# Will this change to a Trainium2 kernel pass its check?

The kernel runs 3 model parts in a row (dino, conformer, roberta) on the 8 cores of one Trainium2 chip. It is written with Tile and Bass and kept as a source tree under src/, which a build step joins into one file. The check builds it, runs it in the instruction-level simulator with the race detector on, and compares the outputs with a reference. The source before the change passes.

## The change

~~~diff
--- a/src/dino/attention.py
+++ b/src/dino/attention.py
@@ -10,7 +10,7 @@
 NOWNED = CORES // 2
 V2_FROM = 2
 WO_UNITS = (4, 6, 8, 10, 12, 14, 16, 23, 26, 27, 28, 29)
-TURN_A = (3, 4)
+TURN_A = 3
 def normalize(k, sec, safe, groups, read_all_first):
     nc, ats, at = k.nc, [], 0
     for acc, _, _ in groups:
@@ -104,13 +104,15 @@
                 next(pair_normal)
             if u == n_pair + 1:
                 next(pair_normal, None)
-            if u - n_pair in TURN_A:
+            if u - n_pair == TURN_A:
                 sec.pe.reach(sec.mixed, 4)
-                peer = u - n_pair == TURN_A[1]
-                mixA_job = turn_mix(k, sec, pair_mix, P, peer, k.mixA, k.bias_qkv[:, BIAS_V01 : BIAS_V01 + 1])
+                bias = k.bias_qkv[:, BIAS_V01 : BIAS_V01 + 1]
+                for peer in (False, True):
+                    mixA_job = turn_mix(k, sec, pair_mix, P, peer, k.mixA, bias, k.acc_ps[:, 1, :] if peer else None)
         use_unit(k, sec, len(units) - 1, units[-1])
         assert next(todo, "over") == "over"
         sec.pe.reach(sec.read, 4)
+        sec.pe.reach(sec.stored, mixA_job)
         k.pe.warm(5, k.acc_ps[:, 1, :])
         sec.dve.reach(sec.used, len(units))
         for _ in normalize(k, sec, k.safe[:, 2:3], head2_groups(k), False):
~~~

## Review

The change makes both turn_mix calls in the loop step of unit n_pair+3 and gives the second call a slice of acc_ps. What does turn_mix in attention.py look like before the change?

~~~text
$ cat -n src/dino/attention.py | sed -n '1,80p'
1	import concourse.bass as bass
2	from src.common.base import ALU, BF16, CORES, P
3	from src.common.evacuate import copy
4	from src.common.softmax import divide
5	from src.dino.config import BIAS_V01, BIAS_V2, CHUNKS, E, NT, TE, TH, TL, VW, chunk_at
6	from src.dino.guard import exact_attention
7	from src.dino.plan import score_tiles
8	from src.dino.scores import HEAD2_BANKS, exp_unit, head2_units, pair_units, score_unit, use_unit
9	from src.dino.side_jobs import Section, jobs, scale_wo
10	NOWNED = CORES // 2
11	V2_FROM = 2
12	WO_UNITS = (4, 6, 8, 10, 12, 14, 16, 23, 26, 27, 28, 29)
13	TURN_A = (3, 4)
14	def normalize(k, sec, safe, groups, read_all_first):
15	    nc, ats, at = k.nc, [], 0
16	    for acc, _, _ in groups:
17	        nc.vector.reciprocal(k.inv[:, at : at + acc.shape[1]], acc[:, :, E])
18	        ats.append(at)
19	        at += acc.shape[1]
20	    nc.vector.drain()
21	    def read(at, acc, mix):
22	        sec.read.mark(divide(nc, mix, acc[:, :, 0:E], k.inv[:, at : at + acc.shape[1]], safe))
23	    def add(mix, exact):
24	        sec.mixed.mark(nc.vector.tensor_tensor(out=mix, in0=mix, in1=exact, op=ALU.add))
25	    if read_all_first:
26	        for at, (acc, mix, _) in zip(ats, groups):
27	            read(at, acc, mix)
28	        yield
29	        nc.vector.drain()
30	        for _, mix, exact in groups:
31	            add(mix, exact)
32	        return
33	    for at, (acc, mix, exact) in zip(ats, groups):
34	        read(at, acc, mix)
35	        nc.vector.drain()
36	        add(mix, exact)
37	        yield
38	def turn_mix(k, sec, src, m, peer, dst, bias, own_bank=None):
39	    nc = k.nc
40	    blocks = dst[:].rearrange("q (b two t) -> q b two t", two=2, t=TL)
41	    turned = (k.side_ps[:] if own_bank is None else own_bank).bitcast(BF16)
42	    side = k.peer_side if peer else k.own_side
43	    def matmuls():
44	        for c, (first, n) in enumerate(CHUNKS):
45	            at = chunk_at(c, peer)
46	            i, rows = at.start // P, slice(at.start % P, at.start % P + n)
47	            k.pe.transpose(turned[0:m, first : first + n], src(i)[rows], rows)
48	        return k.pe.last
49	    def store():
50	        out = blocks[:, :, bass.ds(side, 1), :].rearrange("q b o t -> q (b o) t")
51	        for at, tokens in ((0, P), (TH - E, TE)):
52	            part = slice(0, P) if tokens == P else slice(P, TL)
53	            source = turned[0:m, at : at + NOWNED * tokens].rearrange("q (b t) -> q b t", t=tokens)
54	            last = nc.vector.tensor_scalar_add(out[:, :, part], source, bias)
55	        return last
56	    return sec.side.run(matmuls, store, own_bank is not None)
57	def acc_group(k, bank, c, n, mix, exact):
58	    src = k.acc_ps[:, bank, c * VW : (c + n) * VW].rearrange("p (i c) -> p i c", c=VW)
59	    return src, mix, k.mix_exact[:, exact : exact + n, :]
60	def pair_groups(k):
61	    groups = []
62	    for a, n in ((0, 6), (12, 6), (6, 3), (9, 3)):
63	        h, i = divmod(a, NT)
64	        groups.append(acc_group(k, a // 6, a % 6, n, k.mix[:, i : i + n, h, :], a))
65	    return groups
66	def head2_groups(k):
67	    parts = ((0, 5), (5, NT - 5))
68	    return [acc_group(k, b, 0, n, k.mix[:, i : i + n, 2, :], 2 * NT + i) for b, (i, n) in zip(HEAD2_BANKS, parts)]
69	def attention(k):
70	    score_tiles(k)
71	    exact_attention(k)
72	    section(k)
73	    k.exchange.all_to_all("mixA", k.gotA[:], k.mixA[:], "R p (S t) -> S p R t")
74	    k.exchange.all_to_all("mixB", k.gotB[0:E], k.mixB[:], "R p (S t) -> S p R t")
75	    k.got_all = copy(k.nc, False, k.gotB[E:P, 0::2, :], k.gotB[0:E, 1::2, :])
76	def section(k):
77	    sec, done = Section(k), {}
78	    pair, head2 = pair_units(k), head2_units(k)
79	    units, n_pair = pair + head2, len(pair)
80	    pair_mix = lambda i: k.mix[:, i, 0:2, :].rearrange("p h e -> p (h e)")
~~~

Lines 56 and 64 show that turn_mix passes own_bank is not None as the third argument of sec.side.run and that pair head groups occupy acc_ps banks a // 6, so banks 0, 2 and 1, 1. What does the section loop do around unit n_pair+3, and how are the head2 units ordered there?

~~~text
$ cat -n src/dino/attention.py | sed -n '76,140p'
76	def section(k):
77	    sec, done = Section(k), {}
78	    pair, head2 = pair_units(k), head2_units(k)
79	    units, n_pair = pair + head2, len(pair)
80	    pair_mix = lambda i: k.mix[:, i, 0:2, :].rearrange("p h e -> p (h e)")
81	    head_mix = lambda i: k.mix[:, i, 2, :]
82	    with k.tc.tile_critical(name="attention", done=done):
83	        todo = jobs(k, sec)
84	        score_unit(k, sec, 0, units[0])
85	        score_unit(k, sec, 1, units[1])
86	        next(todo)
87	        for u, unit in enumerate(units):
88	            exp_unit(k, sec, u, unit)
89	            sec.pe.reach(sec.exps, u + 1)
90	            if u + 2 < len(units):
91	                score_unit(k, sec, u + 2, units[u + 2])
92	            if u % 2 or u >= n_pair - V2_FROM:
93	                next(todo, None)
94	            if u in WO_UNITS:
95	                sec.scaled.mark(scale_wo(k, WO_UNITS.index(u)))
96	            if u < n_pair:
97	                use_unit(k, sec, u, unit)
98	            elif u > n_pair:
99	                sec.pe.reach(sec.read, 2)
100	                use_unit(k, sec, u - 1, units[u - 1])
101	            if u == n_pair - 1:
102	                sec.dve.reach(sec.used, n_pair)
103	                pair_normal = normalize(k, sec, k.safe[:, 3:4], pair_groups(k), True)
104	                next(pair_normal)
105	            if u == n_pair + 1:
106	                next(pair_normal, None)
107	            if u - n_pair in TURN_A:
108	                sec.pe.reach(sec.mixed, 4)
109	                peer = u - n_pair == TURN_A[1]
110	                mixA_job = turn_mix(k, sec, pair_mix, P, peer, k.mixA, k.bias_qkv[:, BIAS_V01 : BIAS_V01 + 1])
111	        use_unit(k, sec, len(units) - 1, units[-1])
112	        assert next(todo, "over") == "over"
113	        sec.pe.reach(sec.read, 4)
114	        k.pe.warm(5, k.acc_ps[:, 1, :])
115	        sec.dve.reach(sec.used, len(units))
116	        for _ in normalize(k, sec, k.safe[:, 2:3], head2_groups(k), False):
117	            pass
118	        bias = k.bias_qkv[0:E, BIAS_V2 : BIAS_V2 + 1]
119	        for peer in (False, True):
120	            sec.pe.reach(sec.mixed, 5 + peer)
121	            turn_mix(k, sec, head_mix, E, peer, k.mixB, bias, k.acc_ps[:, 1, :] if peer else None)
122	        nu = len(units)
123	        def finished(count, n, *tiles):
124	            done.setdefault((count.sem, n), []).extend(t[:] for t in tiles)
125	        vectors = k.vectors
126	        finished(sec.exps, nu, *k.score_ps, *k.exp_ring, k.scale)
127	        finished(sec.scores, n_pair, k.q01, k.k01)
128	        finished(sec.scores, nu, k.qk2, k.kq2)
129	        finished(sec.used, nu, k.v)
130	        finished(sec.filled, sec.last_v, k.w_qkv, k.h, k.weight("own_x").whole(), vectors.rows)
131	        finished(sec.filled, sec.side.n, k.consts.zeros)
132	        finished(sec.stored, sec.last_v, vectors.cols, k.bo_ls, k.x2)
133	        finished(sec.stored, mixA_job, k.mixA)
134	        finished(sec.stored, sec.side.n, k.mixB, k.mix, k.side_ps, k.acc_ps, k.consts.ident, k.bias_qkv)
135	        finished(sec.read, sec.read.n)
136	        finished(sec.scaled, sec.scaled.n, *(t for n in ("w_o_a", "w_o_b", "ls_a") for t in k.weight(n).tiles))
137	        finished(sec.mixed, sec.mixed.n, k.inv, k.mix_exact, k.safe)
~~~

Line 9 of attention.py imports Section from src/dino/side_jobs.py. Where does Section.side.run come from?

~~~text
$ cat -n src/dino/side_jobs.py | sed -n '1,80p'
1	from src.common.base import ALU, BF16, P, spread_inner
2	from src.common.evacuate import copy
3	from src.common.order import SideJobs, Waits
4	from src.dino.config import COL_V, E, G, H, KT, NC, NT, TG, V_FIRST
5	from src.dino.params import vec
6	from src.dino.plan import output_weight
7	V2_LATE = (5, 6, 7, 8)
8	class Section:
9	    def __init__(self, k):
10	        count = k.m.counters.count
11	        self.scores = count("scores")
12	        self.exps = count("exps")
13	        self.used = count("used")
14	        self.filled = count("filled")
15	        self.stored = count("stored")
16	        self.read = count("read")
17	        self.mixed = count("mixed")
18	        self.scaled = count("scaled")
19	        self.pe, self.act, self.dve = (Waits(e) for e in (k.nc.tensor, k.nc.scalar, k.nc.vector))
20	        self.side = SideJobs(self.pe, self.dve, self.filled, self.stored)
21	        self.v_job = {(t, h): 0 for t in range(V_FIRST) for h in range(H)}
22	def project_v(k, sec, t, h0, n):
23	    bank, cols = k.side_ps, slice(COL_V + h0 * E, COL_V + (h0 + n) * E)
24	    last_c = NC - 1
25	    if t < last_c:
26	        parts = [(slice(0, P), k.h_own[t])]
27	    elif t > last_c:
28	        parts = [(slice(0, P), k.h_peer[t - NC])]
29	    else:
30	        parts = [(slice(0, E), k.h_own[last_c]), (slice(E, P), k.h_peer[last_c])]
31	    def matmuls():
32	        for j in range(KT):
33	            for rows, h in parts:
34	                k.pe.mm(bank[rows, 0 : n * E], h[:, j, :], k.w_qkv[:, j, cols], j == 0, j == KT - 1)
35	        return k.pe.last
36	    out = k.v[:, t, h0 : h0 + n, 0:E]
37	    store = lambda: copy(k.nc, False, out, bank[:, 0 : n * E].rearrange("p (h e) -> p h e", e=E))
38	    job = sec.side.run(matmuls, store)
39	    sec.v_job.update({(t, h): job for h in range(h0, h0 + n)})
40	def turn_vectors(k, sec):
41	    bank = k.side_ps[:].bitcast(BF16).unsqueeze(1)
42	    sec.side.run(lambda: k.vectors.turn(k.pe, bank), lambda: k.vectors.store(k.nc, bank))
43	def turn_own_x(k, sec):
44	    nc, own_x = k.nc, k.weight("own_x").whole()
45	    for g in range(G):
46	        turned = k.side_ps[:].bitcast(BF16)[:, 0 : KT * TG].rearrange("p (m t) -> p m t", t=TG)
47	        rows = lambda m: own_x[:, g, m * P : (m + 1) * P]
48	        def store():
49	            if g == 0:
50	                nc.vector.drain()
51	                nc.vector.tensor_mul(k.bo_ls[:], vec(k, "b_o", 0, KT), vec(k, "ls_a", 0, KT))
52	                nc.vector.drain()
53	            out = k.x2[:, :, g * TG : (g + 1) * TG]
54	            return nc.vector.tensor_tensor(out=out, in0=turned, in1=spread_inner(k.bo_ls[:], TG), op=ALU.add)
55	        sec.side.run(lambda: k.pe.transpose_tiles(lambda m: turned[:, m, :], rows, range(KT)), store)
56	        yield
57	def scale_wo(k, s):
58	    w = output_weight(k, s)
59	    return k.nc.vector.tensor_tensor(out=w, in0=w, in1=k.weight("ls_a").at(0), op=ALU.mult)
60	def jobs(k, sec):
61	    for t in range(V_FIRST, NT):
62	        project_v(k, sec, t, 0, 2 if t in V2_LATE else H)
63	        yield
64	    turn_vectors(k, sec)
65	    yield
66	    yield from turn_own_x(k, sec)
67	    for t in V2_LATE:
68	        project_v(k, sec, t, 2, 1)
69	        yield
70	    sec.last_v = sec.side.n
~~~

Line 8 of attention.py imports the units and use_unit from src/dino/scores.py. Which acc_ps bank and which bytes does each head2 unit write, and with which start flags?

~~~text
$ cat -n src/dino/scores.py | sed -n '1,80p'
1	from src.common.base import P
2	from src.common.softmax import exp_rows
3	from src.dino.config import E, NT, VW
4	from src.dino.plan import RING, UB
5	NB = NT * NT
6	HEAD2_BANKS = (0, 2)
7	def block_runs(b0, b1):
8	    runs, b = [], b0
9	    while b < b1:
10	        j, i = divmod(b, NT)
11	        n = min(b1 - b, NT - i)
12	        runs.append((j, i * P, n * P, (b - b0) * P))
13	        b += n
14	    return runs
15	class Unit:
16	    def __init__(self, streams, heads, acc, fresh):
17	        self.streams, self.heads, self.acc, self.fresh = streams, heads, acc, fresh
18	def pair_units(k):
19	    acc_ap = lambda a: k.acc_ps[:, a // 6, (a % 6) * VW : (a % 6 + 1) * VW]
20	    acc = lambda half, i: ((half * NT + i) // 6, acc_ap(half * NT + i))
21	    fresh = {0, 1, 2}
22	    return [Unit([(k.k01, k.q01, b, min(b + UB, NB))] * 2, (0, 1), acc, fresh) for b in range(0, NB, UB)]
23	def head2_units(k):
24	    bank = lambda i: HEAD2_BANKS[i // 5]
25	    acc = lambda half, i: (bank(i), k.acc_ps[:, bank(i), (i % 5) * VW : (i % 5 + 1) * VW])
26	    n, fresh, units = (NB + 1) // 2, set(HEAD2_BANKS), []
27	    for b in range(0, n, UB):
28	        streams = [(k.kq2, k.qk2, b, min(b + UB, n))]
29	        if n + b < NB:
30	            streams.append((k.qk2, k.kq2, n + b, min(n + b + UB, NB)))
31	        units.append(Unit(streams, (2, 2), acc, fresh))
32	    return units
33	def score_unit(k, sec, u, unit):
34	    s = k.score_ps[u % 2]
35	    sec.pe.reach(sec.exps, u - 1)
36	    todo = [block_runs(b0, b1) for _, _, b0, b1 in unit.streams]
37	    for r in range(max(map(len, todo))):
38	        for half, runs in enumerate(todo):
39	            if r < len(runs):
40	                keys, queries, _, _ = unit.streams[half]
41	                rows = slice(half * E, (half + 1) * E)
42	                j, q0, n, off = runs[r]
43	                k.pe.mm(s[:, half, off : off + n], keys[rows, j * P : (j + 1) * P], queries[rows, q0 : q0 + n], True, True)
44	    sec.scores.mark(k.pe.last)
45	def exp_unit(k, sec, u, unit):
46	    s, e = k.score_ps[u % 2], k.exp_ring[u % RING]
47	    sec.act.reach(sec.scores, u + 1)
48	    sec.act.reach(sec.used, u + 1 - RING)
49	    n = [(b1 - b0) * P for _, _, b0, b1 in unit.streams]
50	    if n[0] == n[-1] and len(n) == 2:
51	        out, in_ = e[:, :, 0 : n[0]], s[:, :, 0 : n[0]]
52	    else:
53	        assert len(n) == 1
54	        out, in_ = e[:, 0, 0 : n[0]], s[:, 0, 0 : n[0]]
55	    scale = k.scale[:, 1:2] if unit.heads[0] < 2 else k.scale[:, 0:1]
56	    sec.exps.mark(exp_rows(k.nc, out, in_, scale=scale))
57	def use_unit(k, sec, u, unit):
58	    e = k.exp_ring[u % RING]
59	    sec.pe.reach(sec.exps, u + 1)
60	    for half, (_, _, b0, b1) in enumerate(unit.streams):
61	        for b in range(b0, b1):
62	            (j, i), h = divmod(b, NT), unit.heads[half]
63	            sec.pe.reach(sec.stored, sec.v_job[j, h])
64	            bank, out = unit.acc(half, i)
65	            block = e[:, half, (b - b0) * P : (b - b0 + 1) * P]
66	            k.pe.mm(out, block, k.v[:, j, h, :], bank in unit.fresh, j == NT - 1, skip_group_check=True)
67	            unit.fresh.discard(bank)
68	    sec.used.mark(k.pe.last)
~~~

The lines showed bank 1 of acc_ps outside HEAD2_BANKS (0, 2), so head2 units leave it alone, and every side job goes through SideJobs of src/common/order.py. Hazards to decide: the transposes overwriting bank 1 before normalize read it, the third argument skipping a wait on the side bank, the PE warm-up at line 114 overwriting bank 1, and PE or DVE blocking. What do run and reach wait for?

~~~text
$ cat -n src/common/order.py | sed -n '1,80p'
1	from concourse import mybir
2	def raw(inst):
3	    return inst if isinstance(inst, mybir.Instruction) else inst.ins
4	def follow(tc, later, earlier, reason):
5	    info = mybir.DependencyInfo(mybir.DependencyClass.Sync, mybir.DependencyReason.DATA)
6	    tc.add_manual_dep(raw(later), raw(earlier).name, info, reason=reason)
7	def independent(tc, later, earlier, reason):
8	    tc.declare_no_dep(raw(later), raw(earlier).name, reason=reason)
9	class Disjoint:
10	    def __init__(self, tc, reason):
11	        self.tc, self.reason, self.members = tc, reason, []
12	    def add(self, inst):
13	        for earlier in self.members:
14	            independent(self.tc, inst, earlier, self.reason)
15	        self.members.append(inst)
16	        return inst
17	class Counters:
18	    def __init__(self, tc):
19	        self.tc, self.sems = tc, {}
20	    def sem(self, name):
21	        if name not in self.sems:
22	            self.sems[name] = self.tc.alloc_semaphore(name)
23	        return self.sems[name]
24	    def count(self, name):
25	        return Count(self.sem(name))
26	class Count:
27	    def __init__(self, sem):
28	        self.sem, self.n = sem, 0
29	    def mark(self, inst):
30	        inst.then_inc(self.sem, 1)
31	        self.n += 1
32	        return self.n
33	class Waits:
34	    def __init__(self, engine):
35	        self.engine, self.seen = engine, {}
36	    def reach(self, count, n):
37	        if n > self.seen.get(count, 0):
38	            self.engine.wait_ge(count.sem, n)
39	            self.seen[count] = n
40	class SideJobs:
41	    def __init__(self, pe, dve, filled, stored):
42	        self.pe, self.dve, self.filled, self.stored, self.n = pe, dve, filled, stored, 0
43	    def run(self, matmuls, store, own_bank=False):
44	        if not own_bank:
45	            self.pe.reach(self.stored, self.n)
46	        self.filled.mark(matmuls())
47	        self.n += 1
48	        self.dve.reach(self.filled, self.n)
49	        self.stored.mark(store())
50	        return self.n
~~~

Lines 43 to 50 of order.py show that own_bank skips the PE wait on stored before the matmuls, while DVE still waits on filled before the store. So bank 1 relies on mixed reaching 4 and on the new reach. Where are warm, mm, transpose and last of the PE wrapper defined?

~~~text
$ grep -rnE 'def (warm|mm|transpose|last|transpose_tiles|divide|copy|tensor_scalar_add|bank|turn)\b|self\.last\b|\.warm\(' src
src/dino/attention.py:114:        k.pe.warm(5, k.acc_ps[:, 1, :])
src/dino/ln1.py:50:    def turn(self):
src/dino/ln1.py:76:    k.pe.warm(WARM, bank("q01")[:])
src/dino/ln1.py:79:    k.pe.warm(2, bank("q01")[:])
src/common/sums.py:13:    def mm(self, i, k, last=False):
src/common/evacuate.py:2:def copy(nc, on_act, out, in_):
src/common/turn.py:18:    def turn(self, ks, bank):
src/common/turn.py:25:    def copy(self, first, on_act, out):
src/common/arena.py:37:        self.at, self.size, self.first, self.last = arena.plan[name]
src/common/arena.py:98:    def bank(self, name, shape, dtype=F32, place=None):
src/common/stream.py:29:        self.last = [i - RING for i in range(RING)]
src/common/stream.py:63:        i = self.last.index(n - depth) if n - depth in self.last else self.last.index(min(self.last))
src/common/stream.py:64:        self.last[i] = n
src/common/machine.py:35:    def bank(self, name, shape=(P, BANK), dtype=F32, place=None):
src/common/vectors.py:22:    def turn(self, pe, bank):
src/common/pe.py:5:        self.last = None
src/common/pe.py:6:    def mm(self, out, lhsT, rhs, start, stop, **how):
src/common/pe.py:7:        self.last = self.nc.tensor.matmul(out, lhsT=lhsT, rhs=rhs, start=start, stop=stop, **how)
src/common/pe.py:8:        return self.last
src/common/pe.py:12:        return self.last
src/common/pe.py:13:    def transpose(self, out, in_, rows=None):
src/common/pe.py:15:        self.last = self.nc.tensor.transpose(out, in_, self.consts.ident[rows, rows])
src/common/pe.py:16:        return self.last
src/common/pe.py:17:    def transpose_tiles(self, out_of, in_of, ks, rows=None):
src/common/pe.py:20:        return self.last
src/common/pe.py:21:    def warm(self, n, acc):
src/common/pe.py:25:        return self.last
src/common/softmax.py:7:def divide(nc, out, acc, inv, safe=None):
src/roberta/norm.py:40:    def transpose(self, part):
src/roberta/config.py:21:    def bank(self, shape, dtype=F32, n=1):
src/roberta/config.py:23:    def warm(self, n):
src/roberta/config.py:25:        self.pe.warm(n, ps[:])
src/roberta/steps.py:52:warm = lambda n: lambda s: s.k.warm(n)
src/roberta/attention.py:89:    def divide(self, X, g):
src/conformer/project.py:16:    def turn(self, heads, n, raw):
src/conformer/attend.py:29:    def turn(self, j):
src/conformer/attend.py:105:    return c.pe.warm(n, c.psum1("warm")[:])
~~~

The last lines named src/common/pe.py lines 5 to 25 as the place of mm, transpose and warm. What do warm and transpose write, on which partitions, and with which flags on the bank?

~~~text
$ cat -n src/common/pe.py | sed -n '1,30p'
1	from src.common.base import P
2	class Pe:
3	    def __init__(self, nc, consts):
4	        self.nc, self.consts = nc, consts
5	        self.last = None
6	    def mm(self, out, lhsT, rhs, start, stop, **how):
7	        self.last = self.nc.tensor.matmul(out, lhsT=lhsT, rhs=rhs, start=start, stop=stop, **how)
8	        return self.last
9	    def sum(self, out, lhsT_of, rhs_of, ks, start=True, stop=True, **how):
10	        for k in ks:
11	            self.mm(out, lhsT_of(k), rhs_of(k), start and k == ks[0], stop and k == ks[-1], **how)
12	        return self.last
13	    def transpose(self, out, in_, rows=None):
14	        rows = rows or slice(0, in_.shape[0])
15	        self.last = self.nc.tensor.transpose(out, in_, self.consts.ident[rows, rows])
16	        return self.last
17	    def transpose_tiles(self, out_of, in_of, ks, rows=None):
18	        for k in ks:
19	            self.transpose(out_of(k), in_of(k), rows)
20	        return self.last
21	    def warm(self, n, acc):
22	        zeros = self.consts.zeros
23	        for _ in range(n):
24	            self.mm(acc, zeros[:, 0:P], zeros[:], True, True)
25	        return self.last
~~~

The grep named line 7 of src/common/softmax.py as divide, which normalize marks read on. Which engine reads the accumulators in divide, and does the returned instruction come last of them?

~~~text
$ cat -n src/common/softmax.py | sed -n '1,30p'
1	from src.common.base import ACTF, ALU, AXIS_X, F32, P
2	def row_extreme(nc, out, scores, op=ALU.max, negate=False):
3	    return nc.vector.tensor_reduce(out=out, in_=scores, axis=AXIS_X, op=op, negate=negate)
4	def exp_rows(nc, out, scores, shift=None, scale=1.0, total=None):
5	    how = {} if total is None else {"accum_out": total}
6	    return nc.scalar.activation(out, scores, ACTF.Exp, bias=0.0 if shift is None else shift, scale=scale, **how)
7	def divide(nc, out, acc, inv, safe=None):
8	    inv = inv.unsqueeze(2).to_broadcast([inv.shape[0], inv.shape[1], acc.shape[2]])
9	    if safe is None:
10	        return nc.vector.tensor_tensor(out=out, in0=acc, in1=inv, op=ALU.mult)
11	    return nc.vector.scalar_tensor_tensor(out=out, in0=acc, scalar=safe, in1=inv, op0=ALU.mult, op1=ALU.mult)
12	class RowSoftmax:
13	    def __init__(self, layer, area, scores, scale, bufs=(3, 3, 2)):
14	        self.nc, self.scores, self.scale = layer.nc, scores, scale
15	        self.column = lambda name, i: area.tile([P, 1], F32, name=name, bufs=bufs[i])
16	    def find_extreme(self):
17	        top = self.column("top", 0)
18	        row_extreme(self.nc, top[:], self.scores, ALU.max if self.scale > 0 else ALU.min)
19	        self.shift = top
20	        if self.scale != -1.0:
21	            self.shift = self.column("shift", 0)
22	            self.nc.vector.tensor_scalar_mul(self.shift[:], top[:], -self.scale)
23	    def exp(self, out):
24	        self.total = self.column("total", 1)
25	        exp_rows(self.nc, out, self.scores, self.shift[:], self.scale, self.total[:])
26	    def invert(self):
27	        self.inv = self.column("inv", 2)
28	        self.nc.vector.reciprocal(self.inv[:], self.total[:])
~~~

Line 7 of attention.py imports score_tiles from src/dino/plan.py. Do acc_ps and side_ps lie in separate PSUM banks from the score tiles, and what sizes are the units and the ring?

~~~text
$ cat -n src/dino/plan.py | sed -n '1,80p'
1	import concourse.bass as bass
2	from src.common.arena import Banks, Span
3	from src.common.base import BF16, CORES, F32, P
4	from src.common.exchange import Block
5	from src.common.stream import Weight, row_pieces
6	from src.dino.config import (
7	    D, DR, E, FC, FT, G, H, HD, KT, NC, NDR, NFC, NT, ONWARD_CHUNKS, OUT_CHUNKS, PART_TILES, T, TE, TG, TL, VW,
8	    chunk_row,
9	)
10	STAGES = ("ln1", "attention", "oproj", "ln2", "gate_up", "down", "hand_over")
11	AREAS = {
12	    "dino.keep": Span(2048, 8192, "ln1", "hand_over"),
13	    "dino.early": Span(10240, 49152, "ln1", "ln2"),
14	    "dino.last_w": Span(10240, 12288, "gate_up", "hand_over"),
15	    "dino.att": Span(59392, 75104, "ln1", "attention"),
16	    "dino.ln1": Span(134496, 29120, "ln1", "ln1"),
17	    "dino.exps": Span(134496, 12288, "attention", "attention"),
18	    "dino.exact": Span(146784, 16832, "attention", "attention"),
19	    "dino.squares": Span(163616, 6912, "ln1", "ln1"),
20	    "dino.x2": Span(163616, 6912, "attention", "gate_up"),
21	    "dino.exact_more": Span(170528, 5440, "attention", "attention"),
22	    "dino.late": Span(59392, 32768, "oproj", "hand_over"),
23	    "dino.late_w": Span(104960, 49152, "oproj", "gate_up"),
24	    "dino.ln2": Span(154112, 8960, "oproj", "gate_up"),
25	    "dino.rows": Span(154112, 4096, "down", "hand_over"),
26	    "dino.w_o": Span(175968, 36864, "ln1", "oproj"),
27	    "dino.down_w": Span(175968, 36864, "ln2", "hand_over"),
28	}
29	W_SLOT = KT * FC * 2
30	MLP_BANKS = {f"b{i}": Banks(i) for i in range(8)}
31	BANKS = {
32	    "ln1": {
33	        **{f"turned{i}": Banks(i) for i in range(2)},
34	        **{name: Banks(2 + 2 * i, places=2) for i, name in enumerate(("q01", "k01", "qk2"))},
35	    },
36	    "attention": {"score0": Banks(0, 2), "score1": Banks(2, 2), "acc": Banks(4, 3), "side": Banks(7)},
37	    **dict.fromkeys(("oproj", "ln2", "gate_up"), MLP_BANKS),
38	    "down": {"down": Banks(2, places=5), "turned": Banks(0, places=2)},
39	    "hand_over": {
40	        "turned": Banks(0, places=2), "late": Banks(2, places=2), "one": Banks(4, places=2), "own_up": Banks(6, 2),
41	    },
42	}
43	RING = 6
44	UB = 4
45	FIRST_BLOCK = Block(*(f"chunk{c}" for c in range(NC)), "mixA", "mixB")
46	SECOND_BLOCK = Block(
47	    *(f"h2_{g}" for g in range(G)), *(f"part{i}" for i in range(KT // PART_TILES)), "part_sent", "rows", "rows_sent",
48	)
49	def keep_tiles(k):
50	    area = k.area("keep")
51	    k.gotA = area.tile([P, 8, TL], BF16, name="gotA")
52	    k.gotB = area.tile([P, 8, TL], BF16, name="gotB")
53	    k.bias_qkv = area.tile([P, 5], F32, name="bias_qkv")
54	def attention_tiles(k):
55	    area = k.area("att")
56	    k.h = area.tile([P, NT, KT, P], BF16, name="h")
57	    half = k.h[:, NC - 1, :, :].rearrange("p (two j) n -> p two (j n)", two=2)
58	    half = [half[:, i, :].rearrange("p (j n) -> p j n", n=E) for i in range(2)]
59	    k.h_own = [k.h[:, c, :, :] for c in range(NC - 1)] + [half[0]]
60	    k.h_peer = [k.h[:, NC + c, :, :] for c in range(NC - 1)] + [half[1]]
61	    k.exchange.open(FIRST_BLOCK, [k.h, k.gotA, k.gotB])
62	    k.w_qkv = area.tile([P, KT, 3 * HD], BF16, name="w_qkv")
63	    k.q01, k.k01, k.qk2, k.kq2 = (area.tile([P, T], BF16, name=n) for n in ("q01", "k01", "qk2", "kq2"))
64	    k.v = area.tile([P, NT, H, VW], BF16, name="v")
65	    k.mix = area.tile([P, NT, H, E], BF16, name="mix")
66	    k.mixA = area.tile([P, T], BF16, name="mixA")
67	    k.mixB = area.tile([E, T], BF16, name="mixB")
68	    k.inv = area.tile([P, 2 * NT], F32, name="inv")
69	    k.mix_exact = area.tile([P, H * NT, E], BF16, name="mix_exact")
70	    k.nc.gpsimd.memset(k.mix_exact[:], 0.0)
71	    k.nc.gpsimd.memset(k.v[:, :, :, E:VW], 1.0)
72	    area = k.area("ln1")
73	    k.xt = [area.tile([P, D], BF16, name=f"xt{c}") for c in range(NC)]
74	    k.ln1_row = area.tile([1, 2, D], BF16, name="ln1_row")
75	    k.bias_row = area.tile([1, 3, HD], BF16, name="bias_row")
76	def score_tiles(k):
77	    k.exp_ring = [k.area("exps").tile([P, 2, UB * P], BF16, name=f"exp{i}") for i in range(RING)]
78	    k.score_ps = [k.bank(f"score{i}", [P, 2, 512]) for i in range(2)]
79	    k.acc_ps, k.side_ps = k.bank("acc", [P, 3, 512]), k.bank("side")
80	    k.x2 = k.area("x2").tile([P, KT, TL], F32, name="x2")
~~~

Lines 36 and 44 give acc banks 4 to 6, side bank 7 and units of four blocks; stores and divides run on DVE. The pair accumulation in bank 1 uses skip_group_check, while Pe.transpose does not. The transposes write bf16 through a bitcast slice of bank 1. Do the docs say when a start in a PSUM bank with other finished groups is refused, or what start and stop leave pending there?

~~~text
$ grep -rnE 'group check|skip_group|pending|zero region|start=True|accumulation group' docs
(library or docs, not printed)
~~~

The mixA reader is the all_to_all of line 73, under the pair stored and mixA_job. In docs/trainium-docs/memories/02-psum.md, line 139 describes transposes of 1- or 2-byte elements, and lines 166 to 173 the simulator's PSUM model with its group check. Can a transpose into bank 1, after groups that skipped the check, be refused there?

~~~text
$ cat -n docs/trainium-docs/memories/02-psum.md | sed -n '134,174p'
(library or docs, not printed)
~~~

The docs page shows that a matmul with skip_group_check opens no group and that a bf16 transpose overwrites, and in the simulator's model sets no bits; so a transpose into bank 1 finds no open group. Bank 1, the side bank, the counts and the engine order are settled on the lines read.

## Verdict

1. The change issues both mixA turns at the end of the loop step of unit n_pair+3; the peer turn moves from side_ps to bank 1 of acc_ps, and the PE waits for stored at mixA_job before the warm-up.
2. Transposes over unread accumulators: pair_groups read bank 1 on DVE. normalize adds to mix after those reads and a drain, and the PE waits for mixed 4 before either turn. Closed.
3. Head2 units use HEAD2_BANKS (0, 2) of acc_ps. Side is PSUM bank 7, acc 4 to 6. No bytes are shared.
4. SideJobs.run skips the PE wait on stored for the peer turn. Its bank is not side_ps, and the own turn kept its wait; later jobs on side_ps wait for the full count. Closed.
5. The warm-up, and after it the peer mixB turn, overwrite bank 1. This risk weighs most. The new reach waits for the store of the peer turn, because mixA_job is the second result of the loop. Closed.
6. Group check: use_unit skips it and opens no group; the bf16 transpose overwrites.
7. Counts: the PE marks filled, DVE marks stored, in order. The hand-over of mixA uses the later job, which covers both halves.
8. Blocking: DVE waits on filled for transposes that need mixed 4, marked earlier on DVE. No cycle. The Rust race detector was not read; it likely agrees.

Forecast: passes.

## The check

~~~text
tile_stack_dino_conformer_roberta.py: 50 modules, 3585 lines
Relative error of output 0 in the simulator: 3.047e-03
Relative error of output 1 in the simulator: 4.761e-03
Relative error of output 2 in the simulator: 7.100e-03
1 passed
~~~

## What the pass rests on

The check passed, with relative errors of 3.047e-03, 4.761e-03 and 7.100e-03, so it reported nothing unordered. The new PE wait on stored ahead of the warm-up carries the reuse of bank 1. Does the race detector name the warm-up matmul and the DVE reads of bank 1 when that wait is gone?

The new wait lets the PE warm-up overwrite bank 1 of acc_ps after DVE has read the peer turn of mixA from it. Without it, what the PE still waits for between that turn and the warm-up is exps from the scalar engine and read at 4; mixed at 4 and the stores of the V jobs were waited for before that turn. None of these follows the peer store, so the two engines touch bank 1 unordered, although the store likely ends long before in simulated time. The race detector should report it.

~~~diff
--- a/src/dino/attention.py
+++ b/src/dino/attention.py
@@ -112,7 +112,6 @@
         use_unit(k, sec, len(units) - 1, units[-1])
         assert next(todo, "over") == "over"
         sec.pe.reach(sec.read, 4)
-        sec.pe.reach(sec.stored, mixA_job)
         k.pe.warm(5, k.acc_ps[:, 1, :])
         sec.dve.reach(sec.used, len(units))
         for _ in normalize(k, sec, k.safe[:, 2:3], head2_groups(k), False):
~~~

Likely a data race: RaceCondition between a warm-up matmul on the PE that writes bank 1 of acc_ps and a DVE tensor_scalar_add of the peer mixA store that reads it.

~~~text
tile_stack_dino_conformer_roberta.py: 50 modules, 3584 lines
E   concourse.bass_interp.WorkerRaceCondition: Worker process crashed during simulation: 1 (exit code 1), 2 (exit code 1), 3 (exit code 1), 4 (exit code 1), 5 (exit code 1), 6 (exit code 1), 7 (exit code 1), 8 (exit code 1)
E   Worker 1 raised bass_rust.PsumBankConflict: PSUM bank conflict (core 0): PE WRITE(acc_2459) and the earlier DVE READ(acc_2459) both use PSUM bank 5, partitions 0-31, and nothing orders them: the earlier instruction is DVE instruction #125 and engine PE is only synchronized with DVE instructions through #120. Two engines may not access one 2048-byte PSUM bank within the same 32-partition quadrant at the same time, reads included and whether or not their bytes overlap (here partitions 0-127 on DVE and 0-127 on PE): the bank is one single-ported RAM per partition and the hardware does not arbitrate. On trn2 the NEFF runs to completion and NRT reports TRAINIUM_NC_ERROR_TYPE_PSUM_COLLISION (NRT_EXEC_COMPLETED_WITH_ERR, code 1004), a colliding read can return corrupted data and a colliding Activation or DVE write is mostly dropped; measured for every pairing of a PE write, an Activation read or write and a DVE read or write in one block, clean across quadrants and across banks. Order the two with a semaphore wait, or put them on different banks. (neuron-cc's scheduler fences such pairs
E   Prior Instruction I-3147 : DVE TensorScalarPtr out=[dt.bfloat16@mixA_120_set:R[DVE_tmp_52657][[1152, 128], [288, 4], [1, 16]]] in=[dt.bfloat16@acc_2459_set+1536:[[3072, 128], [1, 64]], dt.float32@bias_qkv_107_set+3:[[5, 128], [1, 1]]] op0=AluOpType.add reverse0=False op1=AluOpType.bypass reverse1=False apply_transpose=False is_tensor_scalar_addr=False is_scalar_tensor_tensor=False is_tensor_tensor_scan=False negate_second_output=False  update:S[stored]++1 layer=timed_kernel
E   Current Instruction I-3249 :  PE Matmult wait:S[read]>=4 out=[dt.float32@acc_2459_set+512:[[1536, 128], [1, 512]]] in=[dt.bfloat16@zeros_102_set:[[512, 128], [1, 512]], dt.bfloat16@zeros_102_set:[[512, 128], [1, 128]]] start_tensor_calc=True stop_tensor_calc=True tile_size=(128, 128) tile_position=(0, 0)  layer=timed_kernel
E   Prior READ AP: PhysicalAccessPattern(ap=[[3072, 128], [1, 64]], offset=1536, dtype=dt.bfloat16, dynamic_ap_info=None, memref='acc_2459', memsetref='acc_2459_set', shape_register=None, bass_ap=None)
E   Current WRITE AP: PhysicalAccessPattern(ap=[[1536, 128], [1, 512]], offset=512, dtype=dt.float32, dynamic_ap_info=None, memref='acc_2459', memsetref='acc_2459_set', shape_register=None, bass_ap=None)
E   Prior Instruction Traceback:
E     File "test_sim_stack_dino_conformer_roberta.py", line 1161, in test_tile_stack_dino_conformer_roberta
E       _rtest()
E     File "test_sim_stack_dino_conformer_roberta.py", line 867, in test_tile_stack_dino_conformer_roberta
E       _ret = tile_stack_dino_conformer_roberta_kernel(tc, ins, outs)
E     File "src/main.py:10, in tile_stack_dino_conformer_roberta_kernel
E       schedule__run(tc, {layer: of(layer) for layer in SPECS}, outs)
E     File "src/schedule.py:37, in schedule__run
E       schedule__all_stages(m, d, c, r)
E     File "src/schedule.py:43, in schedule__all_stages
E       dino_attention__attention(d)
E     File "src/dino/attention.py:72, in dino_attention__attention
E       dino_attention__section(k)
E     File "src/dino/attention.py:111, in dino_attention__section
E       mixA_job = dino_attention__turn_mix(k, sec, pair_mix, common_base__P, peer, k.mixA, bias, k.acc_ps[:, 1, :] if peer else None)
E     File "src/dino/attention.py:56, in dino_attention__turn_mix
E       return sec.side.run(matmuls, store, own_bank is not None)
E     File "src/common/order.py:49, in run
E       self.stored.mark(store())
E     File "src/dino/attention.py:54, in store
E       last = nc.vector.tensor_scalar_add(out[:, :, part], source, bias)
E   Current Instruction Traceback:
E     File "test_sim_stack_dino_conformer_roberta.py", line 1161, in test_tile_stack_dino_conformer_roberta
E       _rtest()
E     File "test_sim_stack_dino_conformer_roberta.py", line 867, in test_tile_stack_dino_conformer_roberta
E       _ret = tile_stack_dino_conformer_roberta_kernel(tc, ins, outs)
E     File "src/main.py:10, in tile_stack_dino_conformer_roberta_kernel
E       schedule__run(tc, {layer: of(layer) for layer in SPECS}, outs)
E     File "src/schedule.py:37, in schedule__run
E       schedule__all_stages(m, d, c, r)
E     File "src/schedule.py:43, in schedule__all_stages
E       dino_attention__attention(d)
E     File "src/dino/attention.py:72, in dino_attention__attention
E       dino_attention__section(k)
...
E       self.mm(acc, zeros[:, 0:common_base__P], zeros[:], True, True)
E     File "src/common/pe.py:7, in mm
E       self.last = self.nc.tensor.matmul(out, lhsT=lhsT, rhs=rhs, start=start, stop=stop, **how)
E   (The other workers' errors are in this exception's `raised`, and on stderr.)
1 failed
~~~

## Why

In src/dino/attention.py the change puts the peer mixA turn in bank 1 of acc_ps, which DVE reads in the store and the PE warm-up later overwrites. The new PE wait for the semaphore stored at mixA_job, the count of the peer job, orders the warm-up after that store. With that wait alone removed, the run failed with PsumBankConflict: the warm-up matmul, which waited for read at 4, was unordered with the tensor_scalar_add of the peer store. No run isolates the wait for mixed at 4 before the turns.

In both the source before the change and the version that passed, the warm-up followed a PE wait covering the latest DVE read of bank 1; the run failed where the wait covered just the earlier reads by normalize.

Read before the verdict: src/dino/attention.py:1-80, src/dino/attention.py:76-140, src/dino/side_jobs.py:1-80, src/dino/scores.py:1-80, src/common/order.py:1-80, src/common/pe.py:1-30, src/common/softmax.py:1-30, src/dino/plan.py:1-80, docs/trainium-docs/memories/02-psum.md:134-174.
